# Will this change to a Trainium2 kernel pass its check?

The kernel runs 3 model parts in a row (amd135, samvit, qwen05) on the 8 cores of one Trainium2 chip. It is written with Tile and Bass and kept as a source tree under src/, which a build step joins into one file. The check builds it, runs it in the instruction-level simulator with the race detector on, and compares the outputs with a reference. The source before the change passes.

## The change

~~~diff
--- a/src/amd135/feed.py
+++ b/src/amd135/feed.py
@@ -7,8 +7,8 @@
     outproj.join(k, w["o"], (0, 1, 2, 3))
     outproj.flip_half(k)
     outproj.join(k, w["o"], (4, 5), None)
+    k.nc.tensor.wait_ge(s.summed, 2)
     for i in range(2):
-        k.nc.tensor.wait_ge(s.summed, i + 1)
         norm.flip_blocks(k, sb.xn, i, 2 + i)
     def both(n):
         for i, signal in enumerate((s.gate_done, s.up_done)):
@@ -33,7 +33,7 @@
     nc, s, sb = k.nc, k.s, k.sb
     outproj.mix_operand(k, nc.scalar.copy, nc.scalar.wait_ge, 0)
     outproj.mix_operand(k, nc.scalar.copy, nc.scalar.wait_ge, 1)
-    nc.scalar.wait_ge(s.summed, 2)
+    nc.scalar.wait_ge(s.widened, 2)
     norm.square(k, sb.x[:], sb.hid[:].rearrange("p a f -> p (a f)")[:, 0:768], st)
     nc.scalar.wait_ge(s.scaled, 1)
     for n in range(PIECES):
@@ -43,17 +43,16 @@
     mlp.hid_out(k, PIECES - 1)
 def dve(k, st, gain, last):
     nc, s, sb = k.nc, k.s, k.sb
-    for i in range(2):
-        nc.vector.wait_ge(s.joined, i + 1)
-        outproj.residual(k, i, i, s.summed, sb.xn)
+    outproj.add_residual(k, sb.xn, (0, 1), s.joined, 1, s.summed)
+    outproj.add_residual(k, sb.x, (0, 1), s.joined, 1, s.widened)
     for i in range(2):
         norm.gain_blocks(k, sb.hT2, gain, i, 2 + i)
     nc.vector.wait_ge(s.scaled, 1)
     for n in range(PIECES):
         mlp.gate_times_up(k, n, st[:, 4:5])
-    for i, bank in enumerate(DOWN):
-        nc.vector.wait_ge(s.down_done, 2 * (PIECES - 1) + i + 1)
-        outproj.residual(k, bank, i, s.summed_f, sb.xb, not last)
+    outproj.add_residual(k, sb.xb, DOWN, s.down_done, 2 * PIECES - 1, s.next_in)
+    if not last:
+        outproj.add_residual(k, sb.x, DOWN, s.down_done, 2 * PIECES - 1, s.next_x)
 def run(k, layer, w, loads, last):
     s, sb, bank = k.s, k.sb, k.whole
     st, gain = sb.stats_m, sb.gains[:, GAIN_M[layer] : GAIN_M[layer] + 6]
@@ -61,7 +60,7 @@
         (s.mix_flipped, 2): [sb.mixF[:], sb.mixH[:]],
         (s.mix_ready, 2): [],
         (s.joined, 2): [sb.mixT[:], w["o"][:]],
-        (s.summed, 2): [], (s.cleared, 1): [sb.kq[:]],
+        (s.summed, 2): [], (s.widened, 2): [], (s.cleared, 1): [sb.kq[:]],
         (s.squared, 1): [], (s.scaled, 1): [sb.minus_half[:]], (s.pool_step, 3): [],
         (s.flipped, 2): [sb.xn[:]],
         (s.operand, 2): [sb.gains[:]],
@@ -72,8 +71,10 @@
         (s.hid_flipped, PIECES): [sb.hid[:], sb.tables[:]],
         (s.hid_ready, PIECES): [bank[4], bank[5]],
         (s.down_done, 2 * PIECES): [w[6 + 3 * n][:] for n in range(PIECES)] + [sb.hidT[:]],
-        (s.summed_f, 2): [sb.x[:], sb.xb[:], bank[6], bank[7]],
+        (s.next_in, 2): [sb.x[:], sb.xb[:], bank[6], bank[7]],
     }
+    if not last:
+        done[(s.next_x, 2)] = [sb.x[:], bank[6], bank[7]]
     with k.tc.tile_critical(name=f"amd{layer}_feed", done=done):
         pe(k, w, loads)
         act(k, st)
--- a/src/common/arena.py
+++ b/src/common/arena.py
@@ -37,8 +37,7 @@
     "mask_half": ([128, 320], BF),
     "cos": ([128, 2, 32], BF),
     "sin": ([128, 2, 32], BF),
-    "gains_raw": ([24, 128], BF),
-    "gains_late": ([38, 128], BF),
+    "gains_raw": ([128, 62], BF),
     "gains": ([128, 64], F32),
     "rows": ([65, 2560], BF),
     "qwen_rows": ([1, 1152], BF),
--- a/src/common/consts.py
+++ b/src/common/consts.py
@@ -24,14 +24,9 @@
     nc.gpsimd.dma_start(out=sb.mask_half[:], in_=half_d[bass.ds(k.odd, 1), :, :].rearrange("o p f -> (o p) f"))
     nc.vector.memset(sb.ones[:], 1.0)
     nc.vector.memset(sb.minus_half[:], -0.5)
-def load_gains(k, raw, queue, vectors):
-    for src, at in vectors:
-        n = src.size() // 128
-        flat = src if len(src.shape) == 1 else src.flatten()
-        queue.dma_start(out=raw[at : at + n, :], in_=flat.rearrange("(n p) -> n p", p=128))
-def gains_to_columns(k, raw, n, first, bank):
-    nc, sb = k.nc, k.sb
-    ps = k.banks[bank][:, 0 : n // 2].bitcast(BF)
-    nc.tensor.transpose(ps, raw[0:n, :], sb.ident[0:n, 0:n])
-    nc.vector.tensor_copy(sb.gains[:, first : first + n], ps)
+def load_gains(k, queue, vectors):
+    with k.nc.allow_non_contiguous_dma(reason="a few bytes a partition"):
+        for src, at in vectors:
+            n = src.shape[0] // 128
+            queue.dma_start(out=k.sb.gains_raw[:, at : at + n], in_=src.rearrange("(p n) -> p n", p=128))
 
--- a/src/common/mlp.py
+++ b/src/common/mlp.py
@@ -19,7 +19,7 @@
         nc.tensor.wait_ge(s.hid_ready, n - 1)
     ps = k.banks[FLIP[n % 2]][:, 0:256].bitcast(BF)
     for b in range(4):
-        last = nc.tensor.transpose(ps[:, b * 128 : b * 128 + 128], sb.hid[:, n % 2, b * 128 : b * 128 + 128], sb.ident)
+        last = nc.tensor.transpose(ps[:, b * 128 : b * 128 + 128], sb.hid[:, n % 2, b:512:4], sb.ident)
     last.then_inc(s.hid_flipped, 1)
 def contract(k, n, w, last_piece, row=None):
     nc, sb, s = k.nc, k.sb, k.s
--- a/src/common/norm.py
+++ b/src/common/norm.py
@@ -17,8 +17,7 @@
 def flip_blocks(k, x, i, bank):
     ps = k.banks[bank].bitcast(BF)
     for b in range(3):
-        c = (3 * i + b) * 128
-        last = k.nc.tensor.transpose(ps[:, b * 128 : b * 128 + 128], x[:, c : c + 128], k.sb.ident)
+        last = k.nc.tensor.transpose(ps[:, b * 128 : b * 128 + 128], x[:, 3 * i + b : 768 : 6], k.sb.ident)
     last.then_inc(k.s.flipped, 1)
 def gain_blocks(k, hT, gain, i, bank):
     nc, s = k.nc, k.s
--- a/src/common/outproj.py
+++ b/src/common/outproj.py
@@ -33,13 +33,10 @@
                 p, at = row
                 last = nc.tensor.matmul(out, lhsT=sb.ones[p : p + 1, :], rhs=sb.rows[p : p + 1, at + c.start : at + c.stop], start=False, stop=True)
             last.then_inc(s.joined, 1)
-def residual(k, bank, i, signal, narrow=None, wide=True):
+def add_residual(k, out, banks, ready, first, signal):
     nc, x = k.nc, k.sb.x
-    c = slice(384 * i, 384 * i + 384)
-    ps = k.banks[bank][:, 0:384]
-    if narrow is not None:
-        last = nc.vector.tensor_tensor(narrow[:, c], ps, x[:, c], OP.add)
-    if wide:
-        last = nc.vector.tensor_tensor(x[:, c], ps, x[:, c], OP.add)
-    last.then_inc(signal, 1)
+    for i, bank in enumerate(banks):
+        c = slice(384 * i, 384 * i + 384)
+        nc.vector.wait_ge(ready, first + i)
+        nc.vector.tensor_tensor(out[:, c], k.banks[bank][:, 0:384], x[:, c], OP.add).then_inc(signal, 1)
 
--- a/src/common/signals.py
+++ b/src/common/signals.py
@@ -3,7 +3,7 @@
     "squared scaled pool_step flipped operand "
     "projected evacuated turn_step turned split heads_out values_out "
     "scored maxed rowed row_copied spread raised mixed inverted normed cleared "
-    "mix_flipped mix_ready joined summed summed_f gate_done up_done bent bent_twice hid_done hid_flipped hid_ready down_done "
+    "mix_flipped mix_ready joined summed widened next_in next_x gate_done up_done bent bent_twice hid_done hid_flipped hid_ready down_done "
     "down_step centered aggregated"
 ).split()
 RING = 16
--- a/src/common/stream.py
+++ b/src/common/stream.py
@@ -8,7 +8,7 @@
     def __getitem__(self, index):
         return self.tensor[index]
 def rows_of(src):
-    return src.rearrange("(b p) n -> p b n", p=128)
+    return src.rearrange("(p b) n -> p b n", p=128)
 def whole(t):
     return t[:]
 def head_rows(src):
--- a/src/qwen05/layer.py
+++ b/src/qwen05/layer.py
@@ -12,7 +12,7 @@
     tokens = xn.shape[0]
     ps = k.banks[bank].bitcast(BF)
     for b in range(blocks):
-        nc.tensor.transpose(ps[:, b * tokens : (b + 1) * tokens], xn[:, b * 128 : (b + 1) * 128], sb.ident[0:tokens, 0:tokens])
+        nc.tensor.transpose(ps[:, b * tokens : (b + 1) * tokens], xn[:, b : 128 * blocks : blocks], sb.ident[0:tokens, 0:tokens])
     nc.vector.tensor_tensor(
         hT, ps[:, 0 : blocks * tokens].rearrange("p (b t) -> p b t", b=blocks),
         gain.unsqueeze(2).to_broadcast([128, blocks, tokens]), OP.mult,
--- a/src/qwen05/load.py
+++ b/src/qwen05/load.py
@@ -10,13 +10,13 @@
             for g in range(2):
                 nc.sync.dma_start(out=t[:, b, g], in_=ins[f"qwen05_{name}_past"][b, g, :, :].rearrange("(p t) e -> p t e", p=128))
     for name, c, n in (("q", 0, 896), ("k", 896, 128), ("v", 1024, 128)):
-        nc.sync.dma_start(out=q.qkv[:, :, c : c + n], in_=ins[f"qwen05_w_{name}"][:, :].rearrange("(b p) n -> p b n", p=128))
+        nc.sync.dma_start(out=q.qkv[:, :, c : c + n], in_=ins[f"qwen05_w_{name}"][:, :].rearrange("(p b) n -> p b n", p=128))
     heads = ins["qwen05_w_o"][:, :].rearrange("(g i e) n -> g e i n", g=2, i=7)
     for g in range(2):
         nc.sync.dma_start(out=q.o[64 * g : 64 * g + 64], in_=heads[g])
     for name, t in (("gate", q.gate), ("up", q.up)):
         nc.vector.memset(t[:, :, FF:640], 0.0)
-        nc.sync.dma_start(out=t[:, :, 0:FF], in_=ins[f"qwen05_w_{name}"][:, :].rearrange("(b p) n -> p b n", p=128))
+        nc.sync.dma_start(out=t[:, :, 0:FF], in_=ins[f"qwen05_w_{name}"][:, :].rearrange("(p b) n -> p b n", p=128))
     down = ins["qwen05_w_down"]
     nc.sync.dma_start(out=q.down[:, 0:4, :], in_=down[0:512, :].rearrange("(b p) n -> p b n", p=128))
     nc.sync.dma_start(out=q.down[0:96, 4, :], in_=down[512:608, :])
--- a/src/samvit/feed.py
+++ b/src/samvit/feed.py
@@ -8,8 +8,8 @@
     outproj.join(k, w["o"], (0, 1, 2, 3))
     outproj.flip_half(k)
     outproj.join(k, w["o"], (4, 5), ROWS["o"])
+    k.nc.tensor.wait_ge(s.centered, 2)
     for i in range(2):
-        k.nc.tensor.wait_ge(s.centered, i + 1)
         norm.flip_blocks(k, sb.xn, i, 2 + i)
     def up(n):
         stream.arrived(k, w, 4 + 2 * n, loads)
@@ -41,10 +41,8 @@
         nc.scalar.activation(sb.hid[:, n % 2, :], k.banks[EXPAND[n % 2][0]], ACT.Gelu_apprx_tanh).then_inc(s.hid_done, 1)
 def dve(k, st, gain, bias):
     nc, s, sb = k.nc, k.s, k.sb
-    for i in range(2):
-        nc.vector.wait_ge(s.joined, i + 1)
-        outproj.residual(k, i, i, s.summed)
-    nc.vector.wait_ge(s.summed, 2)
+    outproj.add_residual(k, sb.x, (0, 1), s.joined, 1, s.widened)
+    nc.vector.wait_ge(s.widened, 2)
     norm.moments(k, sb.x, st)
     norm.center(k, sb.x, sb.xn, st)
     for i in range(2):
@@ -53,9 +51,7 @@
         nc.vector.wait_ge(s.hid_flipped, n + 1)
         ps = k.banks[FLIP[n % 2]][:, 0:256].bitcast(BF)
         nc.vector.tensor_copy(sb.hidT[:, n % 3].rearrange("p b t -> p (b t)"), ps).then_inc(s.hid_ready, 1)
-    for i, bank in enumerate(DOWN):
-        nc.vector.wait_ge(s.down_done, 2 * (PIECES - 1) + i + 1)
-        outproj.residual(k, bank, i, s.summed_f, sb.xb, False)
+    outproj.add_residual(k, sb.xb, DOWN, s.down_done, 2 * PIECES - 1, s.next_in)
 def run(k, w, loads):
     s, sb, bank = k.s, k.sb, k.whole
     st = sb.stats_m
@@ -64,7 +60,7 @@
         (s.mix_flipped, 2): [sb.mixF[:], sb.mixH[:]],
         (s.mix_ready, 2): [],
         (s.joined, 2): [sb.mixT[:], w["o"][:]],
-        (s.summed, 2): [],
+        (s.widened, 2): [],
         (s.aggregated, 2): [], (s.squared, 1): [], (s.scaled, 1): [sb.minus_half[:]], (s.pool_step, 1): [],
         (s.centered, 2): [st[:]],
         (s.flipped, 2): [sb.xn[:]],
@@ -74,7 +70,7 @@
         (s.hid_flipped, PIECES): [sb.hid[:], sb.tables[:]],
         (s.hid_ready, PIECES): [bank[4], bank[5]],
         (s.down_done, 2 * PIECES): [w[5 + 2 * n][:] for n in range(PIECES)] + [sb.hidT[:], sb.rows[:], sb.ones[:]],
-        (s.summed_f, 2): [sb.x[:], sb.xb[:], bank[6], bank[7]],
+        (s.next_in, 2): [sb.x[:], sb.xb[:], bank[6], bank[7]],
     }
     with k.tc.tile_critical(name="sam_feed", done=done):
         stream.refill(k, loads, done)
--- a/src/samvit/heads.py
+++ b/src/samvit/heads.py
@@ -16,8 +16,8 @@
         norm.deviation_scale(k, st, EPS)
         norm.center(k, sb.xb, xn, st)
         nc.scalar.copy(sb.x[:], sb.xb[:])
+        nc.tensor.wait_ge(s.centered, 2)
         for i in range(2):
-            nc.tensor.wait_ge(s.centered, i + 1)
             norm.flip_blocks(k, xn, i, 6 + i)
         for i in range(2):
             norm.gain_bias_blocks(k, sb.hT, gain, bias, i, 6 + i)
--- a/src/schedule.py
+++ b/src/schedule.py
@@ -18,23 +18,24 @@
 from src.qwen05 import load as qwen_load
 from src.qwen05.plan import open_plan
 IN_ORDER = {mybir.EngineType.PE, mybir.EngineType.Activation, mybir.EngineType.SP, mybir.EngineType.Pool}
-def gains_late(ins):
-    sam = [(ins[f"samvit_{n}"][:], at - 24) for n, at in (("g_a", sam_config.GAIN_A), ("b_a", sam_config.BIAS_A), ("g_m", sam_config.GAIN_M), ("b_m", sam_config.BIAS_M))]
-    return sam + [(ins["qwen05_g_a"][:], qwen.GAIN_A - 24), (ins["qwen05_g_m"][:], qwen.GAIN_M - 24)]
+def gains(ins):
+    amd = [(ins[f"amd135_{n}"][layer, :], at[layer]) for n, at in (("g_a", amd_config.GAIN_A), ("g_m", amd_config.GAIN_M)) for layer in range(2)]
+    sam = [(ins[f"samvit_{n}"][:], at) for n, at in (("g_a", sam_config.GAIN_A), ("b_a", sam_config.BIAS_A), ("g_m", sam_config.GAIN_M), ("b_m", sam_config.BIAS_M))]
+    return amd, sam + [(ins["qwen05_g_a"][:], qwen.GAIN_A), (ins["qwen05_g_m"][:], qwen.GAIN_M)]
 def prologue(k):
     nc, sb, ins = k.nc, k.sb, k.ins
     nc.scalar.dma_start(out=sb.xb[:], in_=ins["amd135_x"][:, :])
-    consts.load_gains(k, sb.gains_raw, nc.scalar, [(ins["amd135_g_a"][:, :], 0), (ins["amd135_g_m"][:, :], 12)])
+    consts.load_gains(k, nc.scalar, gains(ins)[0])
     consts.load_tables(k)
     nc.scalar.dma_start(out=sb.cos[:, 0, :], in_=ins["amd135_cos"][:, :])
     nc.scalar.dma_start(out=sb.sin[:, 1, :], in_=ins["amd135_sin"][:, :])
     nc.vector.tensor_copy(sb.x[:], sb.xb[:])
     attention.prepare(k)
-    consts.gains_to_columns(k, sb.gains_raw, 24, 0, 5)
+    nc.vector.tensor_copy(sb.gains[:, 0:24], sb.gains_raw[:, 0:24])
     nc.vector.tensor_copy(sb.cos[:, 1, :], sb.cos[:, 0, :])
     nc.vector.tensor_scalar(sb.sin[:, 0, :], sb.sin[:, 1, :], -1.0, None, OP.mult)
 def later_tables(k):
-    consts.load_gains(k, k.sb.gains_late, k.nc.gpsimd, gains_late(k.ins))
+    consts.load_gains(k, k.nc.gpsimd, gains(k.ins)[1])
     sam_loads.bias_rows(k)
     sam_loads.position_biases(k)
     qwen_load.small_tables(k)
@@ -75,7 +76,7 @@
             k, lambda: amd_heads.run(k, 0, a0, []),
             lambda: amd_attend.run(k, 0, heard(a0, *range(4, 12))),
             lambda: amd_feed.run(k, 0, a0, joined(a0, 12, 13, 14, 15) + now(a1, *"kqvo"), False),
-            beside=lambda cc: later_tables(k), between=lambda: consts.gains_to_columns(k, k.sb.gains_late, 38, 24, 5),
+            beside=lambda cc: later_tables(k), between=lambda: nc.vector.tensor_copy(k.sb.gains[:, 24:62], k.sb.gains_raw[:, 24:62]),
         )
         transformer(
             k, lambda: amd_heads.run(k, 1, a1, []),
~~~

## Review

The change alters row interleaving of weights, gain loading, residual sums and the semaphores summed, widened, next_in and next_x. Hazards: weight row pairing, gain column order, sb.x overwritten or read unordered, banks reread, next_in and next_x sharing done tiles, summed count. What do the engine functions of src/amd135/feed.py do with sb.x and sb.xn?

~~~text
$ cat -n src/amd135/feed.py | sed -n '1,80p'
1	from src.common import attention, mlp, norm, outproj, stream
2	from src.common.mlp import DOWN, EXPAND
3	from src.amd135.config import EPS, GAIN_M, PIECES, WIDTH
4	def pe(k, w, loads):
5	    s, sb = k.s, k.sb
6	    outproj.flip_full(k)
7	    outproj.join(k, w["o"], (0, 1, 2, 3))
8	    outproj.flip_half(k)
9	    outproj.join(k, w["o"], (4, 5), None)
10	    for i in range(2):
11	        k.nc.tensor.wait_ge(s.summed, i + 1)
12	        norm.flip_blocks(k, sb.xn, i, 2 + i)
13	    def both(n):
14	        for i, signal in enumerate((s.gate_done, s.up_done)):
15	            stream.arrived(k, w, 4 + 3 * n + i, loads)
16	            mlp.expand(k, n, w[4 + 3 * n + i], EXPAND[n % 2][i], signal, n == 0 and i == 0)
17	    def down(n):
18	        stream.arrived(k, w, 6 + 3 * n, loads)
19	        mlp.contract(k, n, w[6 + 3 * n], n == PIECES - 1)
20	    both(0)
21	    both(1)
22	    mlp.flip_hid(k, 0)
23	    both(2)
24	    down(0)
25	    mlp.flip_hid(k, 1)
26	    both(3)
27	    mlp.flip_hid(k, 2)
28	    down(1)
29	    down(2)
30	    mlp.flip_hid(k, 3)
31	    down(3)
32	def act(k, st):
33	    nc, s, sb = k.nc, k.s, k.sb
34	    outproj.mix_operand(k, nc.scalar.copy, nc.scalar.wait_ge, 0)
35	    outproj.mix_operand(k, nc.scalar.copy, nc.scalar.wait_ge, 1)
36	    nc.scalar.wait_ge(s.summed, 2)
37	    norm.square(k, sb.x[:], sb.hid[:].rearrange("p a f -> p (a f)")[:, 0:768], st)
38	    nc.scalar.wait_ge(s.scaled, 1)
39	    for n in range(PIECES):
40	        mlp.bend_gate(k, n, st[:, 3:4])
41	        if n:
42	            mlp.hid_out(k, n - 1)
43	    mlp.hid_out(k, PIECES - 1)
44	def dve(k, st, gain, last):
45	    nc, s, sb = k.nc, k.s, k.sb
46	    for i in range(2):
47	        nc.vector.wait_ge(s.joined, i + 1)
48	        outproj.residual(k, i, i, s.summed, sb.xn)
49	    for i in range(2):
50	        norm.gain_blocks(k, sb.hT2, gain, i, 2 + i)
51	    nc.vector.wait_ge(s.scaled, 1)
52	    for n in range(PIECES):
53	        mlp.gate_times_up(k, n, st[:, 4:5])
54	    for i, bank in enumerate(DOWN):
55	        nc.vector.wait_ge(s.down_done, 2 * (PIECES - 1) + i + 1)
56	        outproj.residual(k, bank, i, s.summed_f, sb.xb, not last)
57	def run(k, layer, w, loads, last):
58	    s, sb, bank = k.s, k.sb, k.whole
59	    st, gain = sb.stats_m, sb.gains[:, GAIN_M[layer] : GAIN_M[layer] + 6]
60	    done = {
61	        (s.mix_flipped, 2): [sb.mixF[:], sb.mixH[:]],
62	        (s.mix_ready, 2): [],
63	        (s.joined, 2): [sb.mixT[:], w["o"][:]],
64	        (s.summed, 2): [], (s.cleared, 1): [sb.kq[:]],
65	        (s.squared, 1): [], (s.scaled, 1): [sb.minus_half[:]], (s.pool_step, 3): [],
66	        (s.flipped, 2): [sb.xn[:]],
67	        (s.operand, 2): [sb.gains[:]],
68	        (s.gate_done, PIECES): [w[4 + 3 * n][:] for n in range(PIECES)],
69	        (s.up_done, PIECES): [w[5 + 3 * n][:] for n in range(PIECES)] + [sb.hT2[:]],
70	        (s.bent, PIECES): [], (s.bent_twice, PIECES): [],
71	        (s.hid_done, PIECES): [sb.gated[:], st[:], bank[0], bank[2]],
72	        (s.hid_flipped, PIECES): [sb.hid[:], sb.tables[:]],
73	        (s.hid_ready, PIECES): [bank[4], bank[5]],
74	        (s.down_done, 2 * PIECES): [w[6 + 3 * n][:] for n in range(PIECES)] + [sb.hidT[:]],
75	        (s.summed_f, 2): [sb.x[:], sb.xb[:], bank[6], bank[7]],
76	    }
77	    with k.tc.tile_critical(name=f"amd{layer}_feed", done=done):
78	        pe(k, w, loads)
79	        act(k, st)
80	        norm.scale(k, st, WIDTH, EPS, True)
~~~

Which lines of src/amd135 use rows_of, flip_blocks, square or sb.x?

~~~text
$ grep -rnE 'rows_of|flip_blocks|square|sb\.xb?\b|rearrange' src/amd135
src/amd135/feed.py:12:        norm.flip_blocks(k, sb.xn, i, 2 + i)
src/amd135/feed.py:37:    norm.square(k, sb.x[:], sb.hid[:].rearrange("p a f -> p (a f)")[:, 0:768], st)
src/amd135/feed.py:56:        outproj.residual(k, bank, i, s.summed_f, sb.xb, not last)
src/amd135/feed.py:65:        (s.squared, 1): [], (s.scaled, 1): [sb.minus_half[:]], (s.pool_step, 3): [],
src/amd135/feed.py:75:        (s.summed_f, 2): [sb.x[:], sb.xb[:], bank[6], bank[7]],
src/amd135/loads.py:1:from src.common.stream import Piece, head_rows, rows_of, whole
src/amd135/loads.py:6:        w[n] = Piece(k, f"amd{layer}_{n}", i, [128, 6, 768], [(whole, rows_of(ins[f"amd135_w_{n}"][layer, :, :]))])
src/amd135/loads.py:11:            w[4 + 3 * n + i] = Piece(k, f"amd{layer}_{name}{n}", 4 + 3 * n + i, [128, 6, 512], [(whole, rows_of(ins[f"amd135_w_{name}"][layer, :, c]))])
src/amd135/loads.py:12:        w[6 + 3 * n] = Piece(k, f"amd{layer}_down{n}", 6 + 3 * n, [128, 4, 768], [(whole, rows_of(ins["amd135_w_down"][layer, c, :]))])
src/amd135/heads.py:8:    done[(s.split, 4)] += [sb.xb[:], sb.x[:], sb.xn[:]]
src/amd135/heads.py:10:    done |= {(s.squared, 1): [], (s.scaled, 1): [], (s.pool_step, 1): [], (s.flipped, 2): []}
src/amd135/heads.py:14:            norm.flip_blocks(k, sb.xb, i, 6 + i)
src/amd135/heads.py:15:        norm.square(k, sb.x[:], sb.xn[:, 0:768], st)
~~~

Lines 6, 11 and 12 of src/amd135/loads.py take weights through rows_of, and lines 44 to 56 of its feed.py write sb.xn, sb.x and sb.xb on the vector engine. Open: whether expand's banks meet the later sb.x add. What does src/common/mlp.py wait for before it writes the EXPAND banks?

~~~text
$ cat -n src/common/mlp.py | sed -n '1,65p'
1	from src.common.kinds import ACT, BF, OP
2	EXPAND, FLIP, DOWN = ((0, 1), (2, 3)), (4, 5), (6, 7)
3	def expand(k, n, w, bank, signal, first_waits, row=None):
4	    nc, sb, s = k.nc, k.sb, k.s
5	    if n >= 2:
6	        nc.tensor.wait_ge(s.hid_done, n - 1)
7	    for b in range(6):
8	        if first_waits and b in (0, 3):
9	            nc.tensor.wait_ge(s.operand, 1 + b // 3)
10	        last = nc.tensor.matmul(k.banks[bank], lhsT=sb.hT2[:, b, :], rhs=w[:, b, :], start=b == 0, stop=b == 5 and row is None)
11	    if row is not None:
12	        p, c = row
13	        last = nc.tensor.matmul(k.banks[bank], lhsT=sb.ones[p : p + 1, :], rhs=sb.rows[p : p + 1, c : c + 512], start=False, stop=True)
14	    last.then_inc(signal, 1)
15	def flip_hid(k, n):
16	    nc, sb, s = k.nc, k.sb, k.s
17	    nc.tensor.wait_ge(s.hid_done, n + 1)
18	    if n >= 2:
19	        nc.tensor.wait_ge(s.hid_ready, n - 1)
20	    ps = k.banks[FLIP[n % 2]][:, 0:256].bitcast(BF)
21	    for b in range(4):
22	        last = nc.tensor.transpose(ps[:, b * 128 : b * 128 + 128], sb.hid[:, n % 2, b * 128 : b * 128 + 128], sb.ident)
23	    last.then_inc(s.hid_flipped, 1)
24	def contract(k, n, w, last_piece, row=None):
25	    nc, sb, s = k.nc, k.sb, k.s
26	    nc.tensor.wait_ge(s.hid_ready, n + 1)
27	    for i, bank in enumerate(DOWN):
28	        c = slice(i * 384, i * 384 + 384)
29	        for b in range(4):
30	            last = nc.tensor.matmul(
31	                k.banks[bank][:, 0:384], lhsT=sb.hidT[:, n % 3, b, :], rhs=w[:, b, c],
32	                start=n == 0 and b == 0, stop=last_piece and b == 3 and row is None,
33	            )
34	        if last_piece and row is not None:
35	            p, at = row
36	            last = nc.tensor.matmul(k.banks[bank][:, 0:384], lhsT=sb.ones[p : p + 1, :], rhs=sb.rows[p : p + 1, at + c.start : at + c.stop], start=False, stop=True)
37	        last.then_inc(s.down_done, 1)
38	def bend_gate(k, n, half_scale):
39	    nc, sb, s = k.nc, k.sb, k.s
40	    nc.scalar.wait_ge(s.gate_done, n + 1)
41	    if n >= 2:
42	        nc.scalar.wait_ge(s.hid_done, n - 1)
43	    nc.scalar.activation(sb.gated[:, n % 2, :], k.banks[EXPAND[n % 2][0]], ACT.Tanh, scale=half_scale).then_inc(s.bent, 1)
44	def hid_out(k, n):
45	    nc, sb, s = k.nc, k.sb, k.s
46	    nc.scalar.wait_ge(s.hid_flipped, n + 1)
47	    ps = k.banks[FLIP[n % 2]][:, 0:256].bitcast(BF)
48	    nc.scalar.copy(sb.hidT[:, n % 3].rearrange("p b t -> p (b t)"), ps).then_inc(s.hid_ready, 1)
49	def gate_times_up(k, n, half_square):
50	    nc, sb, s = k.nc, k.sb, k.s
51	    g, u = (k.banks[b] for b in EXPAND[n % 2])
52	    t = sb.gated[:, n % 2, :]
53	    nc.vector.wait_ge(s.bent, n + 1)
54	    nc.vector.scalar_tensor_tensor(t, t, 1.0, g, OP.add, OP.mult).then_inc(s.bent_twice, 1)
55	    nc.vector.wait_ge(s.bent_twice, n + 1)
56	    nc.vector.wait_ge(s.up_done, n + 1)
57	    if n >= 2:
58	        nc.vector.wait_ge(s.hid_flipped, n - 1)
59	    nc.vector.scalar_tensor_tensor(sb.hid[:, n % 2, :], t, half_square, u, OP.mult, OP.mult).then_inc(s.hid_done, 1)
~~~

The read of src/amd135/feed.py showed the order of sums but not the helper bodies. How do flip_blocks, gain_blocks, square, moments and center of src/common/norm.py wait and signal?

~~~text
$ cat -n src/common/norm.py | sed -n '1,80p'
1	from src.common.kinds import ACT, BF, OP
2	def square(k, x, junk, st):
3	    k.nc.scalar.activation(junk, x, ACT.Square, accum_out=st[:, 0:1]).then_inc(k.s.squared, 1)
4	def scale(k, st, width, eps, halves):
5	    nc, s, n = k.nc, k.s, st.shape[0]
6	    nc.gpsimd.wait_ge(s.squared, 1)
7	    nc.gpsimd.tensor_scalar(st[:, 1:2], st[:, 0:1], 1.0 / width, eps, OP.mult, OP.add).then_inc(s.pool_step, 1)
8	    nc.gpsimd.wait_ge(s.pool_step, 1)
9	    last = nc.gpsimd.tensor_tensor(st[:, 2:3], st[:, 1:2], k.sb.minus_half[0:n], OP.pow)
10	    if halves:
11	        last.then_inc(s.pool_step, 1)
12	        nc.gpsimd.wait_ge(s.pool_step, 2)
13	        nc.gpsimd.tensor_scalar(st[:, 3:4], st[:, 2:3], 0.5, None, OP.mult).then_inc(s.pool_step, 1)
14	        nc.gpsimd.wait_ge(s.pool_step, 3)
15	        last = nc.gpsimd.tensor_tensor(st[:, 4:5], st[:, 3:4], st[:, 2:3], OP.mult)
16	    last.then_inc(s.scaled, 1)
17	def flip_blocks(k, x, i, bank):
18	    ps = k.banks[bank].bitcast(BF)
19	    for b in range(3):
20	        c = (3 * i + b) * 128
21	        last = k.nc.tensor.transpose(ps[:, b * 128 : b * 128 + 128], x[:, c : c + 128], k.sb.ident)
22	    last.then_inc(k.s.flipped, 1)
23	def gain_blocks(k, hT, gain, i, bank):
24	    nc, s = k.nc, k.s
25	    nc.vector.wait_ge(s.flipped, i + 1)
26	    ps = k.banks[bank][:, 0:192].bitcast(BF).rearrange("p (b t) -> p b t", b=3)
27	    g = gain[:, 3 * i : 3 * i + 3].unsqueeze(2).to_broadcast([128, 3, 128])
28	    nc.vector.tensor_tensor(hT[:, 3 * i : 3 * i + 3, :], ps, g, OP.mult).then_inc(s.operand, 1)
29	def moments(k, x, st):
30	    nc, s = k.nc, k.s
31	    for i in range(2):
32	        nc.vector.bn_stats(st[:, 6 * i : 6 * i + 6], x[:, 384 * i : 384 * i + 384]).then_inc(s.aggregated, 1)
33	    nc.vector.wait_ge(s.aggregated, 2)
34	    nc.vector.bn_aggr(st[:, 12:14], st[:, 0:12]).then_inc(s.squared, 1)
35	def deviation_scale(k, st, eps):
36	    nc, s = k.nc, k.s
37	    nc.gpsimd.wait_ge(s.squared, 1)
38	    nc.gpsimd.tensor_scalar(st[:, 14:15], st[:, 13:14], eps, None, OP.add).then_inc(s.pool_step, 1)
39	    nc.gpsimd.wait_ge(s.pool_step, 1)
40	    nc.gpsimd.tensor_tensor(st[:, 15:16], st[:, 14:15], k.sb.minus_half[:], OP.pow).then_inc(s.scaled, 1)
41	def center(k, x, xn, st):
42	    nc, s = k.nc, k.s
43	    nc.vector.wait_ge(s.scaled, 1)
44	    for i in range(2):
45	        c = slice(384 * i, 384 * i + 384)
46	        nc.vector.tensor_scalar(xn[:, c], x[:, c], st[:, 12:13], st[:, 15:16], OP.subtract, OP.mult).then_inc(s.centered, 1)
47	def gain_bias_blocks(k, hT, gain, bias, i, bank):
48	    nc, s = k.nc, k.s
49	    nc.vector.wait_ge(s.flipped, i + 1)
50	    ps = k.banks[bank][:, 0:192].bitcast(BF)
51	    for b in range(3):
52	        n = 3 * i + b
53	        last = nc.vector.tensor_scalar(hT[:, n, :], ps[:, b * 128 : b * 128 + 128], gain[:, n : n + 1], bias[:, n : n + 1], OP.mult, OP.add)
54	    last.then_inc(s.operand, 1)
~~~

The grep of src/amd135 showed sb.x, sb.xb and sb.xn of heads.py under split 4 and a square of sb.x, not the start of the section. What orders these reads after the previous layer's feed?

~~~text
$ cat -n src/amd135/heads.py | sed -n '1,60p'
1	from src.common import norm, qkv, stream
2	from src.amd135.config import EPS, GAIN_A, WIDTH
3	def run(k, layer, w, loads):
4	    nc, sb, s = k.nc, k.sb, k.s
5	    st, gain = sb.stats_a, sb.gains[:, GAIN_A[layer] : GAIN_A[layer] + 6]
6	    done = qkv.finished(k, w, True)
7	    done[(s.projected, 6)] += [st[:]]
8	    done[(s.split, 4)] += [sb.xb[:], sb.x[:], sb.xn[:]]
9	    done[(s.operand, 2)] += [sb.gains[:], sb.minus_half[:]]
10	    done |= {(s.squared, 1): [], (s.scaled, 1): [], (s.pool_step, 1): [], (s.flipped, 2): []}
11	    with k.tc.tile_critical(name=f"amd{layer}_heads", done=done):
12	        stream.refill(k, loads, done)
13	        for i in range(2):
14	            norm.flip_blocks(k, sb.xb, i, 6 + i)
15	        norm.square(k, sb.x[:], sb.xn[:, 0:768], st)
16	        norm.scale(k, st, WIDTH, EPS, False)
17	        for i in range(2):
18	            norm.gain_blocks(k, sb.hT, gain, i, 6 + i)
19	        qkv.pe(k, w, None)
20	        qkv.act(k, st[:, 2:3])
21	        qkv.dve(k, True)
~~~

Open: how done maps a tile listed under two semaphores, and how counts restart. The documents may state the contract in prose. Which lines of docs mention tile_critical, done or the race detector's treatment of one engine?

~~~text
$ grep -rnE 'tile_critical|\bdone=|race detector|same engine|non_contiguous|alloc_semaphore' docs
(library or docs, not printed)
~~~

By 02-tile.md line 147, a tile that stands under more than one key of done counts as finished once each of those keys has been reached. The qwen05 transpose at line 15 of src/qwen05/layer.py is now interleaved, but the qwen05 down rows at line 21 of load.py are not. Which callers use that transpose, and with which weights?

~~~text
$ cat -n src/qwen05/layer.py | sed -n '1,80p'
1	from src.common import exchange
2	from src.common.kinds import ACT, BF, FREE, OP
3	from src.qwen05.config import BLOCKS, EPS, FF_BLOCKS, GAIN_A, GAIN_M, OWN, TILES, TOKENS, WIDTH
4	def rms_scale(k, x, xn, width, eps, st):
5	    nc = k.nc
6	    nc.scalar.activation(xn, x, ACT.Square, accum_out=st[:, 0:1])
7	    nc.gpsimd.tensor_scalar(st[:, 1:2], st[:, 0:1], width * eps, None, OP.add)
8	    nc.gpsimd.tensor_tensor(st[:, 2:3], st[:, 1:2], k.sb.minus_half[0 : x.shape[0]], OP.pow)
9	    nc.vector.tensor_scalar(xn, x, st[:, 2:3], width**0.5, OP.mult, OP.mult)
10	def flip_and_gain(k, xn, hT, gain, blocks, bank):
11	    nc, sb = k.nc, k.sb
12	    tokens = xn.shape[0]
13	    ps = k.banks[bank].bitcast(BF)
14	    for b in range(blocks):
15	        nc.tensor.transpose(ps[:, b * tokens : (b + 1) * tokens], xn[:, b * 128 : (b + 1) * 128], sb.ident[0:tokens, 0:tokens])
16	    nc.vector.tensor_tensor(
17	        hT, ps[:, 0 : blocks * tokens].rearrange("p (b t) -> p b t", b=blocks),
18	        gain.unsqueeze(2).to_broadcast([128, blocks, tokens]), OP.mult,
19	    )
20	def cache_transposes(k, q):
21	    nc, sb = k.nc, k.sb
22	    for b in range(OWN):
23	        for half in range(2):
24	            bank = 4 + 2 * b + half
25	            ps = k.banks[bank].bitcast(BF)
26	            for i in range(8):
27	                for g in range(2):
28	                    nc.tensor.transpose(ps[64 * g : 64 * g + 64, i * 128 : i * 128 + 128], q.past_k[:, b, g, 8 * half + i, :], sb.ident)
29	            nc.vector.tensor_copy(sb.cacheT[:, b, 1024 * half : 1024 * half + 1024], ps)
30	def share_input(k, q):
31	    nc, sb = k.nc, k.sb
32	    with exchange.open_exchange(k, [q.t_rows_in], 1) as cc:
33	        exchange.send(cc, 0, q.t_rows_in[:], sb.xb[1:32:2, :], "R p f -> S p R f", q.t_rows_in[:], repeat=True)
34	    nc.vector.tensor_copy(q.t_x[:, 0:768], q.t_rows_in[:, 0, :])
35	    nc.vector.tensor_copy(q.t_x[:, 768:896], q.t_rows_in[:, 0, 0:128])
36	def qkv(k, q):
37	    nc, sb = k.nc, k.sb
38	    rms_scale(k, q.t_x[:], sb.xn[0:TOKENS, :], WIDTH, EPS, sb.stats_q[0:TOKENS, 0:4])
39	    flip_and_gain(k, sb.xn[0:TOKENS, :], q.t_hT[:], sb.gains[:, GAIN_A : GAIN_A + BLOCKS], BLOCKS, 3)
40	    parts = ((0, 0, 448), (1, 448, 448), (2, 896, 256))
41	    for bank, c, n in parts:
42	        for b in range(BLOCKS):
43	            nc.tensor.matmul(k.banks[bank][0:TOKENS, 0:n], lhsT=q.t_hT[:, b, :], rhs=q.qkv[:, b, c : c + n], start=b == 0, stop=False)
44	        nc.tensor.matmul(k.banks[bank][0:TOKENS, 0:n], lhsT=sb.ones[0:1, 0:TOKENS], rhs=sb.qwen_rows[0:1, c : c + n], start=False, stop=True)
45	    nc.scalar.copy(q.t_qk[:, 0:448], k.banks[0][0:TOKENS, 0:448])
46	    nc.scalar.copy(q.t_qk[:, 448:896], k.banks[1][0:TOKENS, 0:448])
47	    nc.scalar.copy(q.t_qk[:, 896:1024], k.banks[2][0:TOKENS, 0:128])
48	    nc.scalar.copy(q.t_v[:], k.banks[2][0:TOKENS, 128:256])
49	    def pairs(t):
50	        return t[:].rearrange("p (h t e) -> p h t e", h=16, t=2)
51	    cos = sb.qwen_cos[:].unsqueeze(1).to_broadcast([TOKENS, 16, 2, 32])
52	    nc.vector.tensor_tensor(pairs(q.t_turn_a), pairs(q.t_qk), cos, OP.mult)
53	    for t in range(2):
54	        sin = sb.qwen_sin[:, t : t + 1, :].to_broadcast([TOKENS, 16, 32])
55	        nc.vector.tensor_tensor(pairs(q.t_turn_b)[:, :, t, :], pairs(q.t_qk)[:, :, 1 - t, :], sin, OP.mult)
56	    nc.vector.tensor_tensor(q.t_qk[:], q.t_turn_a[:], q.t_turn_b[:], OP.add)
57	def own_tokens(k, q):
58	    nc, sb = k.nc, k.sb
59	    ps = k.banks[0][:, :]
60	    for g in range(2):
61	        for i in range(7):
62	            h = 7 * g + i
63	            nc.tensor.matmul(ps[64 * g : 64 * g + 64, 2 * i : 2 * i + 2], lhsT=q.t_qk[:, 64 * h : 64 * h + 64], rhs=sb.own_cols[:], start=True, stop=True)
64	    nc.tensor.matmul(k.banks[1][:, 0:2], lhsT=q.t_qk[:, 896:1024], rhs=sb.own_cols[:], start=True, stop=True)
65	    for b in range(OWN):
66	        nc.tensor.matmul(k.banks[2][0:1, 128 * b : 128 * b + 128], lhsT=sb.own_cols[:, b : b + 1], rhs=q.t_v[:], start=True, stop=True)
67	    nc.vector.memset(q.t_q_blocks[:], 0.0)
68	    for g in range(2):
69	        rows = slice(64 * g, 64 * g + 64)
70	        nc.vector.tensor_copy(q.t_q_blocks[rows, :, 7 * g : 7 * g + 7], ps[rows, 0:14].rearrange("p (i b) -> p b i", b=2))
71	    nc.vector.tensor_copy(q.t_new_kT[:], k.banks[1][:, 0:2])
72	    nc.scalar.copy(q.t_new_v[:].rearrange("o b f -> o (b f)"), k.banks[2][0:1, 0:256])
73	def attention(k, q):
74	    nc, sb = k.nc, k.sb
75	    st = sb.stats_q
76	    for b in range(OWN):
77	        rows = slice(32 * b, 32 * b + 32)
78	        for n in range(4):
79	            nc.tensor.matmul(k.banks[n][rows, :], lhsT=q.t_q_blocks[:, b, :], rhs=sb.cacheT[:, b, 512 * n : 512 * n + 512], start=True, stop=True)
80	        nc.tensor.matmul(k.banks[4][rows, 0:1], lhsT=q.t_q_blocks[:, b, :], rhs=q.t_new_kT[:, b : b + 1], start=True, stop=True)
~~~

The grep of docs pointed to docs/trainium-docs/programming-models/02-tile.md for sections with done. Which further rules bind the keys, their counts and the tiles left out?

~~~text
$ cat -n docs/trainium-docs/programming-models/02-tile.md | sed -n '118,176p'
(library or docs, not printed)
~~~

Line 6 of src/amd135/loads.py uses rows_of for names not printed, and the o weight may be among them. Which lines of src/amd135/loads.py use Piece, head_rows or the names that the loader loops over?

~~~text
$ grep -rnE 'for .* in |head_rows|Piece\(' src/amd135/loads.py
1:from src.common.stream import Piece, head_rows, rows_of, whole
5:    for i, n in enumerate("kqv"):
6:        w[n] = Piece(k, f"amd{layer}_{n}", i, [128, 6, 768], [(whole, rows_of(ins[f"amd135_w_{n}"][layer, :, :]))])
7:    w["o"] = Piece(k, f"amd{layer}_o", 3, [128, 6, 768], head_rows(ins["amd135_w_o"][layer, :, :]))
8:    for n in range(PIECES):
10:        for i, name in enumerate(("gate", "up")):
11:            w[4 + 3 * n + i] = Piece(k, f"amd{layer}_{name}{n}", 4 + 3 * n + i, [128, 6, 512], [(whole, rows_of(ins[f"amd135_w_{name}"][layer, :, c]))])
12:        w[6 + 3 * n] = Piece(k, f"amd{layer}_down{n}", 6 + 3 * n, [128, 4, 768], [(whole, rows_of(ins["amd135_w_down"][layer, c, :]))])
~~~

The o weight of amd135 uses head_rows. src/qwen05/layer.py was read to line 80, and its feed-forward part was not printed. Does the hidden tile match the unchanged down rows?

~~~text
$ cat -n src/qwen05/layer.py | sed -n '105,165p'
105	    nc, sb = k.nc, k.sb
106	    ps = k.banks[7][:, 0:32].bitcast(BF)
107	    nc.tensor.transpose(ps, q.t_mix[:], sb.ident[0:64, 0:64])
108	    for g in range(2):
109	        rows = slice(64 * g, 64 * g + 64)
110	        src = ps[rows, :].rearrange("p (b i) -> p i b", b=2)[:, 7 * g : 7 * g + 7, :]
111	        nc.vector.tensor_copy(q.t_mixT[rows], src)
112	    nc.vector.tensor_copy(q.t_xb[:], q.t_x[:])
113	    for n in range(2):
114	        c = slice(448 * n, 448 * n + 448)
115	        out = k.banks[n][0:OWN, 0:448]
116	        nc.tensor.matmul(out, lhsT=sb.own_cols[:], rhs=q.t_xb[:, c], start=True, stop=False)
117	        for i in range(BLOCKS):
118	            nc.tensor.matmul(out, lhsT=q.t_mixT[:, i, :], rhs=q.o[:, i, c], start=False, stop=i == BLOCKS - 1)
119	        nc.vector.tensor_copy(q.t_x1[:, c], out)
120	def share_h(k, q):
121	    nc, sb = k.nc, k.sb
122	    rms_scale(k, q.t_x1[:], q.t_own_h[:], WIDTH, EPS, sb.stats_q[0:OWN, 12:16])
123	    nc.vector.tensor_copy(q.t_x1_hi[:], q.t_x1[:])
124	    nc.vector.tensor_tensor(q.t_x1_lo[:], q.t_x1[:], q.t_x1_hi[:], OP.subtract)
125	    with exchange.open_exchange(k, [q.t_all_h], 1) as cc:
126	        exchange.send(cc, 0, q.t_all_h[:], q.t_own_h[:], "R b f -> S (R b) f", q.t_all_h[:], repeat=True)
127	    flip_and_gain(k, q.t_all_h[:], q.t_hT[:], sb.gains[:, GAIN_M : GAIN_M + BLOCKS], BLOCKS, 3)
128	def feed_forward(k, q):
129	    nc, sb = k.nc, k.sb
130	    for bank, w in ((4, q.gate), (5, q.up)):
131	        for f in range(FF_BLOCKS):
132	            for b in range(BLOCKS):
133	                nc.tensor.matmul(k.banks[bank][:, 16 * f : 16 * f + 16], lhsT=w[:, b, 128 * f : 128 * f + 128], rhs=q.t_hT[:, b, :], start=b == 0, stop=b == BLOCKS - 1)
134	    n = FF_BLOCKS * TOKENS
135	    g, u = k.banks[4][:, 0:n], k.banks[5][:, 0:n]
136	    nc.scalar.activation(q.t_act[:], g, ACT.Tanh, scale=0.5)
137	    nc.vector.scalar_tensor_tensor(q.t_act[:], q.t_act[:], 1.0, g, OP.add, OP.mult)
138	    nc.vector.scalar_tensor_tensor(q.t_hidT[:].rearrange("p f t -> p (f t)"), q.t_act[:], 0.5, u, OP.mult, OP.mult)
139	    for i in range(2):
140	        c = slice(448 * i, 448 * i + 448)
141	        out = k.banks[6 + i][0:TOKENS, 0:448]
142	        nc.tensor.matmul(out, lhsT=sb.own_rows[:], rhs=q.t_x1_hi[:, c], start=True, stop=False)
143	        nc.tensor.matmul(out, lhsT=sb.own_rows[:], rhs=q.t_x1_lo[:, c], start=False, stop=False)
144	        for f in range(FF_BLOCKS):
145	            rows = 128 if f < 4 else 96
146	            nc.tensor.matmul(out, lhsT=q.t_hidT[0:rows, f, :], rhs=q.down[0:rows, f, c], start=False, stop=f == FF_BLOCKS - 1)
147	        nc.vector.tensor_copy(q.t_part[:, c], out)
148	def collect(k, q):
149	    nc, sb = k.nc, k.sb
150	    with exchange.open_exchange(k, [q.t_parts], 1) as cc:
151	        exchange.send(cc, 0, q.t_parts[:], q.t_part[:], "R t f -> S (R t) f", q.t_parts[:], repeat=True)
152	    for i in range(2):
153	        c = slice(448 * i, 448 * i + 448)
154	        nc.tensor.matmul(k.banks[i][0:TOKENS, 0:448], lhsT=sb.sum_cores[:], rhs=q.t_parts[:, c], start=True, stop=True)
155	        nc.vector.tensor_copy(q.t_y[:, c], k.banks[i][0:TOKENS, 0:448])
156	    nc.sync.dma_start(out=k.outs[2][:, :], in_=q.t_y[:])
~~~

qwen05 down rows match hidden rows made directly from gate columns. Does src/common/qkv.py pair block b of hT with block b of k, q and v?

~~~text
$ cat -n src/common/qkv.py | sed -n '1,75p'
1	from src.common.kinds import ACT, BF, OP
2	BANK = (0, 1, 2, 3, 4, 5)
3	SPLIT_BANK = (6, 7, 0, 1)
4	def project_half(k, i, w, row):
5	    nc, sb, s, bank = k.nc, k.sb, k.s, k.banks[BANK[i]]
6	    c = slice(384 * (i % 2), 384 * (i % 2) + 384)
7	    for b in range(6):
8	        if i == 0 and b in (0, 3):
9	            nc.tensor.wait_ge(s.operand, 1 + b // 3)
10	        last = nc.tensor.matmul(bank[:, 0:384], lhsT=sb.hT[:, b, :], rhs=w[:, b, c], start=b == 0, stop=b == 5 and row is None)
11	    if row is not None:
12	        p, at = row
13	        last = nc.tensor.matmul(bank[:, 0:384], lhsT=sb.ones[p : p + 1, :], rhs=sb.rows[p : p + 1, at + c.start : at + c.stop], start=False, stop=True)
14	    last.then_inc(s.projected, 1)
15	def split_heads(k, i):
16	    nc, sb, s = k.nc, k.sb, k.s
17	    nc.tensor.wait_ge(s.turned, i + 1)
18	    ps = k.banks[SPLIT_BANK[i]][0:64, 0:384].bitcast(BF)
19	    for h in range(6):
20	        last = nc.tensor.transpose(ps[:, h * 128 : h * 128 + 128], sb.turned[:, i, h * 64 : h * 64 + 64], sb.ident)
21	    last.then_inc(s.split, 1)
22	def pe(k, w, rows):
23	    for i in range(4):
24	        project_half(k, i, w["kq"[i // 2]], rows and rows["kq"[i // 2]])
25	    split_heads(k, 0)
26	    split_heads(k, 1)
27	    project_half(k, 4, w["v"], rows and rows["v"])
28	    split_heads(k, 2)
29	    split_heads(k, 3)
30	    project_half(k, 5, w["v"], rows and rows["v"])
31	def heads(ap, n):
32	    v = ap.rearrange("q (j t f) -> q j t f", j=2, t=3)
33	    return v[:, :, 0:3:2, :], v[:, :, 1, :]
34	def four(t, i):
35	    return t[:, 4 * i : 4 * i + 4].rearrange("q (j t) f -> q j t f", j=2)
36	def keys_message(k, copy, i):
37	    full, half = heads(k.banks[SPLIT_BANK[i]][0:64, 0:384].bitcast(BF), 128)
38	    out = four(k.sb.send_kq, i)
39	    copy(out[:, :, :, 0:128], full).then_inc(k.s.heads_out, 1)
40	    copy(out[:, :, :, 128:256], half.unsqueeze(2).to_broadcast([64, 2, 2, 128])).then_inc(k.s.heads_out, 1)
41	def queries_message(k, copy, i):
42	    full, half = heads(k.banks[SPLIT_BANK[2 + i]][0:64, 0:384].bitcast(BF), 128)
43	    out = four(k.sb.send_kq, i)
44	    copy(out[:, :, :, 256:384], full).then_inc(k.s.heads_out, 1)
45	    copy(out[:, :, :, 384:448], half.rearrange("q j (p f) -> q j p f", p=2)).then_inc(k.s.heads_out, 1)
46	def values_message(k, copy, i):
47	    full, half = heads(k.banks[BANK[4 + i]][:, 0:384], 64)
48	    out = four(k.sb.send_v, i)
49	    copy(out[:, :, :, 0:64], full).then_inc(k.s.values_out, 1)
50	    copy(out[:, :, :, 65:129], half.unsqueeze(2).to_broadcast([128, 2, 2, 64])).then_inc(k.s.values_out, 1)
51	def act(k, scale):
52	    nc, sb, s = k.nc, k.sb, k.s
53	    def scaled(out, src):
54	        return nc.scalar.copy(out, src) if scale is None else nc.scalar.activation(out, src, ACT.Copy, scale=scale)
55	    if scale is not None:
56	        nc.scalar.wait_ge(s.scaled, 1)
57	    for i in range(4):
58	        nc.scalar.wait_ge(s.projected, i + 1)
59	        scaled((sb.turned if scale is None else sb.raw)[:, i, :], k.banks[BANK[i]][:, 0:384]).then_inc(s.turned if scale is None else s.evacuated, 1)
60	    nc.scalar.wait_ge(s.split, 1)
61	    keys_message(k, nc.scalar.copy, 0)
62	    nc.scalar.wait_ge(s.projected, 5)
63	    values_message(k, scaled, 0)
64	    nc.scalar.wait_ge(s.split, 3)
65	    queries_message(k, nc.scalar.copy, 0)
66	    nc.scalar.wait_ge(s.projected, 6)
67	    values_message(k, scaled, 1)
68	def turn(k, i):
69	    nc, sb, s = k.nc, k.sb, k.s
70	    raw, a, b = (t.rearrange("p (h t e) -> p h t e", h=6, t=2) for t in (sb.raw[:, i, :], sb.turn_a[:, i % 2, :], sb.turn_b[:, i % 2, :]))
71	    nc.vector.wait_ge(s.evacuated, i + 1)
72	    nc.vector.tensor_tensor(a, raw, sb.cos[:].unsqueeze(1).to_broadcast([128, 6, 2, 32]), OP.mult).then_inc(s.turn_step, 1)
73	    for t in range(2):
74	        sin = sb.sin[:, t : t + 1, :].to_broadcast([128, 6, 32])
75	        nc.vector.tensor_tensor(b[:, :, t, :], raw[:, :, 1 - t, :], sin, OP.mult).then_inc(s.turn_step, 1)
~~~

qkv.py line 10 pairs block b of sb.hT with block b of each weight, which answers the pairing question. Still open: the semaphore limit, small-DMA write granularity and strided-operand limits.

## Verdict

1. The change renumbers contraction rows from b*128+p to p*blocks+b, loads gains directly as columns, and splits the sums.
2. Pairing: rows_of, flip_blocks, flip_hid and the gains of amd135 and samvit use p*6+b or p*4+b; qkv.py 10, mlp.py 10 and 31 pair block b with block b. The o weight of amd135 uses head_rows (loads.py line 7). qwen05 uses p*7+b for its gains, qkv, gate and up; its hidden tile comes straight from gate columns (layer.py 133, 138), so the unchanged down rows fit.
3. Banks 0 and 1: summed 2 no longer covers the later sb.x sum. mlp.py 9 makes PE wait for operand, which the vector engine raises in gain_blocks after that sum, in program order.
4. sb.x: square waits for widened 2. The final sum reads sb.x after scaled, which follows squared and that wait. samvit waits for widened 2 itself.
5. Layer 1 (weighs most): PE's transposes of sb.xb (heads.py 14) write banks 6 and 7, so they wait for next_x as well as next_in. Banks 6, 7 and sb.x stand under both keys, and 02-tile.md 147 requires all keys; sb.xb needs next_in alone. The values in done are taken relative to the entry of each section. The last layer omits next_x and never adds it.
6. Open: semaphore limit, granularity of small DMA writes, PE stride limits; each likely harmless.

Forecast: passes.

## The check

~~~text
tile_stack_amd135_samvit_qwen05.py: 27 modules, 1352 lines
Relative error of output 0 in the simulator: 6.247e-03
Relative error of output 1 in the simulator: 7.866e-03
Relative error of output 2 in the simulator: 8.755e-03
1 passed
~~~

## What the pass rests on

The changed kernel passed, with relative errors of 6.247e-03, 7.866e-03 and 8.755e-03, so the check accepted the reordered sums and rows. Left unshown is which order carries that. Does the listing of sb.x and banks 6 and 7 under next_x in src/amd135/feed.py order layer 1 after the second final sum?

The next_x key tells Tile that sb.x and banks 6 and 7 of layer 0 stay busy until the second final sum has read the banks and written sb.x. With an empty list, next_in 2 alone counts as their end. Layer 1's heads section may then square sb.x on the scalar engine and transpose sb.xb into banks 6 and 7 on PE while the vector engine still runs that sum. The detector should report a read of sb.x, or a write of bank 6 or 7, that nothing orders with it.

~~~diff
--- a/src/amd135/feed.py
+++ b/src/amd135/feed.py
@@ -74,7 +74,7 @@
         (s.next_in, 2): [sb.x[:], sb.xb[:], bank[6], bank[7]],
     }
     if not last:
-        done[(s.next_x, 2)] = [sb.x[:], bank[6], bank[7]]
+        done[(s.next_x, 2)] = []
     with k.tc.tile_critical(name=f"amd{layer}_feed", done=done):
         pe(k, w, loads)
         act(k, st)
~~~

Data race: the detector likely raises RaceCondition in layer 1's heads section, on sb.x between the scalar square and the vector sum, or on bank 6 or 7 between PE's transpose and that sum.

~~~text
tile_stack_amd135_samvit_qwen05.py: 27 modules, 1352 lines
E   concourse.bass_interp.WorkerRaceCondition: Worker process crashed during simulation: 1 (exit code 1), 2 (exit code 1), 3 (exit code 1), 4 (exit code 1), 5 (exit code 1), 6 (exit code 1), 7 (exit code 1), 8 (exit code 1)
E   Worker 1 raised bass_rust.PsumBankConflict: PSUM bank conflict (core 0): DVE READ(bank6) and the earlier PE WRITE(bank6) both use PSUM bank 6, partitions 0-31, and nothing orders them: the earlier instruction is PE instruction #335 and engine DVE is only synchronized with PE instructions through #332. Two engines may not access one 2048-byte PSUM bank within the same 32-partition quadrant at the same time, reads included and whether or not their bytes overlap (here partitions 0-127 on PE and 0-127 on DVE): the bank is one single-ported RAM per partition and the hardware does not arbitrate. On trn2 the NEFF runs to completion and NRT reports TRAINIUM_NC_ERROR_TYPE_PSUM_COLLISION (NRT_EXEC_COMPLETED_WITH_ERR, code 1004), a colliding read can return corrupted data and a colliding Activation or DVE write is mostly dropped; measured for every pairing of a PE write, an Activation read or write and a DVE read or write in one block, clean across quadrants and across banks. Order the two with a semaphore wait, or put them on different banks. (neuron-cc's scheduler fences such pairs, in a 
E   Prior Instruction I-1024 :  PE Matmult wait:S[flipped]>=4 out=[dt.bfloat16@bank6_set+256:[[1024, 128], [1, 128]]] in=[dt.bfloat16@timed_kernel/tables_122_set:[[512, 128], [1, 128]], dt.bfloat16@timed_kernel/xb_95_set+2:[[768, 128], [6, 128]]] start_tensor_calc=True stop_tensor_calc=True is_transpose=True tile_size=(128, 128) tile_position=(0, 0)  update:S[flipped]++1 layer=timed_kernel
E   Current Instruction I-974 : DVE TensorTensor wait:S[down_done]>=7 out=[dt.float32@timed_kernel/x_94_set:[[768, 128], [1, 384]]] in=[dt.float32@bank6_set:[[512, 128], [1, 384]], dt.float32@timed_kernel/x_94_set:[[768, 128], [1, 384]]] op=AluOpType.add  update:S[next_x]++1 layer=timed_kernel
E   Prior WRITE AP: PhysicalAccessPattern(ap=[[1024, 128], [1, 128]], offset=256, dtype=dt.bfloat16, dynamic_ap_info=None, memref='bank6', memsetref='bank6_set', shape_register=None, bass_ap=None)
E   Current READ AP: PhysicalAccessPattern(ap=[[512, 128], [1, 384]], offset=0, dtype=dt.float32, dynamic_ap_info=None, memref='bank6', memsetref='bank6_set', shape_register=None, bass_ap=None)
E   Prior Instruction Traceback:
E     File "test_sim_stack_amd135_samvit_qwen05.py", line 1161, in test_tile_stack_amd135_samvit_qwen05
E       _rtest()
E     File "test_sim_stack_amd135_samvit_qwen05.py", line 867, in test_tile_stack_amd135_samvit_qwen05
E       _ret = tile_stack_amd135_samvit_qwen05_kernel(tc, ins, outs)
E     File "src/main.py:16, in tile_stack_amd135_samvit_qwen05_kernel
E       schedule__run(tc, ins, outs)
E     File "src/schedule.py:81, in schedule__run
E       schedule__transformer(
E     File "src/schedule.py:46, in schedule__transformer
E       heads()
E     File "src/schedule.py:82, in <lambda>
E       k, lambda: amd135_heads__run(k, 1, a1, []),
E     File "src/amd135/heads.py:14, in amd135_heads__run
E       common_norm__flip_blocks(k, sb.xb, i, 6 + i)
E     File "src/common/norm.py:20, in common_norm__flip_blocks
E       last = k.nc.tensor.transpose(ps[:, b * 128 : b * 128 + 128], x[:, 3 * i + b : 768 : 6], k.sb.ident)
E   Current Instruction Traceback:
E     File "test_sim_stack_amd135_samvit_qwen05.py", line 1161, in test_tile_stack_amd135_samvit_qwen05
E       _rtest()
E     File "test_sim_stack_amd135_samvit_qwen05.py", line 867, in test_tile_stack_amd135_samvit_qwen05
E       _ret = tile_stack_amd135_samvit_qwen05_kernel(tc, ins, outs)
E     File "src/main.py:16, in tile_stack_amd135_samvit_qwen05_kernel
E       schedule__run(tc, ins, outs)
E     File "src/schedule.py:75, in schedule__run
E       schedule__transformer(
E     File "src/schedule.py:55, in schedule__transformer
E       feed()
E     File "src/schedule.py:78, in <lambda>
E       lambda: amd135_feed__run(k, 0, a0, joined(a0, 12, 13, 14, 15) + now(a1, *"kqvo"), False),
E     File "src/amd135/feed.py:83, in amd135_feed__run
E       amd135_feed__dve(k, st, gain, last)
E     File "src/amd135/feed.py:55, in amd135_feed__dve
E       common_outproj__add_residual(k, sb.x, common_mlp__DOWN, s.down_done, 2 * amd135_config__PIECES - 1, s.next_x)
E     File "src/common/outproj.py:41, in common_outproj__add_residual
E       nc.vector.tensor_tensor(out[:, c], k.banks[bank][:, 0:384], x[:, c], common_kinds__OP.add).then_inc(signal, 1)
E   (The other workers' errors are in this exception's `raised`, and on stderr.)
1 failed
~~~

## Why

In src/amd135/feed.py the change splits layer 0's final sum into two passes over banks 6 and 7: the first writes sb.xb and raises next_in, the second writes sb.x and raises next_x. The version that passed lists sb.x and both banks under both keys. With the next_x list emptied, worker 1 raised PsumBankConflict on bank 6: nothing ordered layer 1's PE transpose (src/amd135/heads.py line 14) and layer 0's vector sum that raises next_x. That run does not isolate sb.x or bank 7, and no run isolates the row pairing or the operand wait.

In the source before the change and in the version that passed, the values listed for banks 6 and 7 in layer 0's feed covered the last sum reading them; with only the earlier pass's value listed for them, the run failed.

Read before the verdict: src/amd135/feed.py:1-80, src/common/mlp.py:1-65, src/common/norm.py:1-80, src/amd135/heads.py:1-60, src/qwen05/layer.py:1-80, docs/trainium-docs/programming-models/02-tile.md:118-176, src/qwen05/layer.py:105-165, src/common/qkv.py:1-75.
